# Will this change to a Trainium2 kernel pass its check?

The kernel runs 3 model parts in a row (gemma270, modernb, openelm) on the 8 cores of one Trainium2 chip. It is written with Tile and Bass and kept as a source tree under src/, which a build step joins into one file. The check builds it, runs it in the instruction-level simulator with the race detector on, and compares the outputs with a reference. The source before the change passes.

## The change

~~~diff
--- a/src/common/stream.py
+++ b/src/common/stream.py
@@ -1,3 +1,4 @@
+from src.common.order import after
 START = 6
 ROW = 640
 class Stream:
@@ -8,11 +9,12 @@
         self.count, self.ring = 0, START
         self.held, self.sent = [], []
         self.waiting, self.live = [], {}
-    def aside(self, queue, name, tile, pieces):
+    def aside(self, queue, name, tile, pieces, behind=()):
         sem = self.core.tc.alloc_semaphore(name)
-        with self.core.tc.tile_critical(name=name, done={(sem, 16 * len(pieces)): [tile]}):
+        with self.core.tc.tile_critical(name=name, done={(sem, 16 * len(pieces)): [tile]}) as section:
             for place, src in pieces:
                 queue.dma_start(out=tile[place] if isinstance(place, tuple) else place, in_=src).then_inc(sem, 16)
+        after(self.core, section, *behind)
     def under_way(self, n):
         self.ring = n
     def into(self, tile, pieces):
--- a/src/gemma270/front.py
+++ b/src/gemma270/front.py
@@ -1,9 +1,9 @@
 from src.common.arena import view
-from src.common.hw import ACT
+from src.common.hw import ACT, ALU
 from src.common.matmul import cols
 from src.common.pipe import Pipe
 from src.gemma270.attend import BANK_KEYS
-from src.gemma270.config import A, B, DIM, EPS, GROUPS, HEAD
+from src.gemma270.config import A, B, DIM, EPS, G_A, G_A2, G_KN, GAINS, HEAD
 from src.gemma270.project import norm_tiles
 from src.gemma270.qkv import KeysValues, Queries, go
 TILES = (0, 1, 2), (3, 4)
@@ -45,6 +45,17 @@
             out, src = self.core.tile(name), view(self.banks[2], 4, ROWS)[:, 2 * j : 2 * j + 2, :].rearrange("p s i -> p i s")
             emit = lambda: self.nc.vector.tensor_copy(out[:].rearrange("p (i s) -> p i s", s=2), src)
             self.pipe.dve(emit, writes=[out], banks=[2])
+    def gain_columns(self):
+        out, rows, gains, v = self.banks[7][:, 256 : 256 + GAINS], self.core.tile("gain_rows"), self.core.tile("gains"), self.nc.vector
+        emit = lambda: self.nc.tensor.matmul(out, rows[:], self.ident[0:GAINS, 0:GAINS], start=True, stop=True)
+        self.pipe.pe(emit, reads=[rows, self.ident], banks=[7])
+        self.pipe.dve(lambda: v.tensor_copy(gains[:, 0:GAINS], out), writes=[gains], banks=[7])
+        def scale():
+            for first, count, scale, shift in ((G_A, 10, DIM**0.5, DIM**0.5), (G_KN, 4, HEAD**0.5, 0.0), (G_A2, 30, DIM**0.5, DIM**0.5)):
+                cut = gains[:, first : first + count]
+                done = v.tensor_scalar(cut, cut, scale, shift, ALU.mult, ALU.add)
+            return done
+        self.pipe.dve(scale, reads=[gains], writes=[gains], single=False)
     def fill(self, n):
         self.pipe.fill(self.banks[SPARE], SPARE, n)
     def run(self):
@@ -53,6 +64,7 @@
             for half in range(2):
                 self.turn_tokens(half)
                 self.columns(half, A)
+            self.gain_columns()
             self.fill(1)
             a.square(), a.scale()
             a.add_up()
@@ -64,7 +76,6 @@
             self.fill(2)
             a.norm()
             a.project_keys()
-            go(pipe, "g.go")
             self.angles()
             b.add_up()
             a.key_square(), a.turn()
@@ -72,6 +83,7 @@
             a.project_values()
             a.key_rstd(), a.combine()
             a.key(), a.value()
+            go(pipe, "g.go")
             b.scale(), b.rstd(), b.norm()
             self.fill(3)
             b.project_keys(), b.project_values()
--- a/src/gemma270/stretches.py
+++ b/src/gemma270/stretches.py
@@ -90,13 +90,16 @@
         kv.key_rstd()
         att.place(1, True)
         kv.combine()
-        go(pipe, "g.go2")
         out.project()
         kv.key()
+        go(pipe, "g.go2")
         kv.value()
         q.project(pipe, 0)
-        finish(out, between=lambda: (q.square(pipe, 0), q.project(pipe, 1), q.square(pipe, 1), pipe.fill(sums, 1, 4)))
-    return pipe.anchors, q
+        turns = [step for part in range(2) for step in q.turn(pipe, part)]
+        finish(out, between=lambda: (turns[0](), q.square(pipe, 0), q.project(pipe, 1), q.square(pipe, 1), pipe.fill(sums, 1, 4)))
+        for step in turns[1:]:
+            step()
+    return pipe.anchors
 class WideAttention(Attention):
     def __init__(self, pipe, i, wide, two, mix):
         places = {4: (wide, 0, 0), 3: (two, 0, 4), 2: (wide, 0, 0)}
@@ -185,13 +188,6 @@
         kv.value()
         q.square(pipe, 0)
     return pipe.anchors, q
-def turn_queries(core, q):
-    pipe = Pipe(core, "g1.turnB")
-    q.adopt(pipe)
-    with pipe.section():
-        for part in range(len(q.places)):
-            for step in q.turn(pipe, part):
-                step()
 def behind_a(core, ffn):
     pipe = Pipe(core, "g1.behindA")
     wide, two = pipe.bank(0, [3 * BANK_KEYS]), pipe.bank(4, [2 * BANK_KEYS])
--- a/src/schedule.py
+++ b/src/schedule.py
@@ -47,9 +47,6 @@
         stream.aside(nc.gpsimd, name, *load)
     weights = g_plan.weights(core.ins, 0)
     stream.queue([x, weights[0], turn, *weights[1:3]])
-    consts.gain_columns(core, gains, 0, g_config.GAINS)
-    root = 640.0**0.5
-    scale_gains(core, [(g_config.G_A, 10, root, root), (g_config.G_KN, 4, 16.0, 0.0), (g_config.G_A2, 30, root, root)])
 def late_tables(core):
     consts.gain_columns(core, core.tile("gain_rows2"), g_config.GAINS, 88)
     scale_gains(core, [(m_config.G_A, 24, 768.0**0.5, 0.0), (o_config.G_M, 12, 1536.0**0.5, 0.0), (o_config.G_KN, 1, 8.0, 0.0)])
@@ -57,7 +54,7 @@
     m_load.key_positions(core)
     m_load.to_columns(core)
     m_load.mask(core)
-PAUSE = 11
+PAUSE = 13
 def gemma(core):
     ex = g_qkv.exchange(core, 0)
     end, queries = g_front.front(core)
@@ -65,7 +62,8 @@
         sent = g_qkv.send(core, 0, g, ex)
     ex.close()
     rows = core.tile("gain_rows2")
-    core.stream.aside(core.nc.gpsimd, "late_gains", rows, consts.gain_pieces(rows, g_config.GAINS, m_config.gain_rows(core.ins) + o_config.gain_rows(core.ins)))
+    pieces = consts.gain_pieces(rows, g_config.GAINS, m_config.gain_rows(core.ins) + o_config.gain_rows(core.ins))
+    core.stream.aside(core.nc.gpsimd, "late_gains", rows, pieces, [sent])
     core.stream.under_way(3)
     core.stream.hold(core.tile("g.go"))
     core.stream.queue([*g_plan.weights(core.ins, 0)[3:], *g_plan.weights(core.ins, 1)[:PAUSE]])
@@ -86,7 +84,7 @@
     core.stream.release(*g_plan.gated_weights(0))
     return ffn, ex
 def second_layer(core, before, ex):
-    _, q = stretches.behind_b(core, 1, before)
+    stretches.behind_b(core, 1, before)
     sent = g_qkv.send(core, 1, B, ex)
     ex.close()
     core.stream.hold(core.tile("g.go2"))
@@ -94,7 +92,6 @@
     core.stream.under_way(2)
     core.stream.queue([*m_plan.weights(core.ins), o_plan.cache(core)[0]])
     core.stream.release("g1.w_k", "g1.w_v", "g1.w_q")
-    stretches.turn_queries(core, q)
     a, b = Ffn(core, 1, A), Ffn(core, 1, B)
     stretches.behind_a(core, a)
     core.stream.release("g1.w_o")
~~~

## Review

The diff moves gain_columns and its scaling from src/schedule.py into the front's Pipe, delays two go calls, raises PAUSE to 13 and puts late_gains behind the last send. How does src/schedule.py load gains, scale them, and order the holds, queues and releases around these hunks?

~~~text
$ cat -n src/schedule.py | sed -n '1,80p'
1	from src.common import consts, core as core_module
2	from src.common.arena import Arena, Buf
3	from src.common.exchange import arrived
4	from src.common.hw import BF16, F32
5	from src.common.order import behind
6	from src.common.stream import Stream
7	from src.gemma270 import config as g_config, front as g_front, load as g_load, output as g_output, plan as g_plan, qkv as g_qkv, stretches
8	from src.gemma270.config import A, B
9	from src.gemma270.ffn import Ffn
10	from src.gemma270.last import Last
11	from src.modernb import attend as m_attend, config as m_config, ffn as m_ffn, load as m_load, plan as m_plan, qkv as m_qkv
12	from src.openelm import attend as o_attend, cache as o_cache, config as o_config, ffn as o_ffn, output as o_output, plan as o_plan, project as o_project, qkv as o_qkv
13	STAGES = ["load"] + g_plan.STAGES[:3] + ["late"] + g_plan.STAGES[3:]
14	STAGES += ["o.cache", "m.qkv", "m.att", "m.out", "m.ffn", "o.qkv", "o.att", "o.out", "o.ffn", "end"]
15	def buffers():
16	    shared = [
17	        Buf("tables", [168], F32, "load", "late"),
18	        Buf("gain_rows", [128], BF16, "load", "load", parts=48),
19	        Buf("gain_rows2", [128], BF16, "load", "late", parts=40),
20	        Buf("gains", [88], F32, "load", "end"),
21	        Buf("ident", [128], BF16, "load", "end"),
22	        Buf("ones", [128], BF16, "load", "end"),
23	        Buf("zeros", [512], BF16, "load", "end"),
24	        Buf("head_ones", [128], BF16, "load", "end"),
25	        Buf("turn", [128], BF16, "late", "end"),
26	        Buf("owner", [40], BF16, "late", "end"),
27	        Buf("mine", [8], F32, "load", "end"),
28	        Buf("where", [2], F32, "load", "late"),
29	        Buf("eps", [8], F32, "load", "end"),
30	    ]
31	    return shared + g_plan.buffers() + m_plan.buffers() + o_plan.buffers()
32	def scale_gains(core, parts):
33	    g = core.tile("gains")
34	    for first, count, scale, shift in parts:
35	        consts.affine(core, g[:, first : first + count], g[:, first : first + count], scale, shift)
36	def begin(core):
37	    core.act.want("Exp")
38	    consts.make(core)
39	    core.warm.start(8)
40	    g_load.key_positions(core)
41	    x, turn = g_load.loads(core)
42	    stream, nc = core.stream, core.nc
43	    gains = core.tile("gain_rows")
44	    stream.aside(nc.scalar, "gains", gains, consts.gain_pieces(gains, 0, g_config.gain_rows(core.ins)))
45	    consts.where(core)
46	    for name, load in (("angles", m_load.loads(core)), ("tables", consts.table_load(core)), ("mine", consts.mine_load(core))):
47	        stream.aside(nc.gpsimd, name, *load)
48	    weights = g_plan.weights(core.ins, 0)
49	    stream.queue([x, weights[0], turn, *weights[1:3]])
50	    consts.gain_columns(core, gains, 0, g_config.GAINS)
51	    root = 640.0**0.5
52	    scale_gains(core, [(g_config.G_A, 10, root, root), (g_config.G_KN, 4, 16.0, 0.0), (g_config.G_A2, 30, root, root)])
53	def late_tables(core):
54	    consts.gain_columns(core, core.tile("gain_rows2"), g_config.GAINS, 88)
55	    scale_gains(core, [(m_config.G_A, 24, 768.0**0.5, 0.0), (o_config.G_M, 12, 1536.0**0.5, 0.0), (o_config.G_KN, 1, 8.0, 0.0)])
56	    consts.unpack_tables(core)
57	    m_load.key_positions(core)
58	    m_load.to_columns(core)
59	    m_load.mask(core)
60	PAUSE = 11
61	def gemma(core):
62	    ex = g_qkv.exchange(core, 0)
63	    end, queries = g_front.front(core)
64	    for g in (A, B):
65	        sent = g_qkv.send(core, 0, g, ex)
66	    ex.close()
67	    rows = core.tile("gain_rows2")
68	    core.stream.aside(core.nc.gpsimd, "late_gains", rows, consts.gain_pieces(rows, g_config.GAINS, m_config.gain_rows(core.ins) + o_config.gain_rows(core.ins)))
69	    core.stream.under_way(3)
70	    core.stream.hold(core.tile("g.go"))
71	    core.stream.queue([*g_plan.weights(core.ins, 0)[3:], *g_plan.weights(core.ins, 1)[:PAUSE]])
72	    core.stream.release("g0.w_k", "g0.w_v", "g0.w_q")
73	    with behind(core, *end, sent):
74	        g_load.mask(core)
75	    return second_layer(core, *first_layer(core, queries))
76	def first_layer(core, queries):
77	    stretches.first(core, queries)
78	    end = stretches.attend_b(core)
79	    with behind(core, *end):
80	        late_tables(core)
~~~

Line 18 keeps gain_rows only from load to load, while the diff now reads it inside the front; line 44 loads it on the scalar queue, and lines 70-72 order hold, queue and release. Following g_plan from line 31: which stages do src/gemma270/plan.py buffers take, and which might share the bytes of gain_rows?

~~~text
$ cat -n src/gemma270/plan.py | sed -n '1,80p'
1	from src.common.arena import Buf
2	from src.common.hw import BF16, F32, I32
3	from src.common.stream import rows_of
4	from src.gemma270.config import A, DIM_TILES, GROUPS, HIDDEN_TILES, LAYERS, TOKENS
5	STAGES = ["g0.front", "g0.first", "g0.attendB", "g0.ffnA", "g0.behindA", "g0.ffnB", "g1.behindB", "g1.behindA", "g1.ffnB", "g1.postB"]
6	ATTEND = [("g0.first", "g0.attendB"), ("g1.behindB", "g1.behindA")]
7	HOME = [("g0.first", "g0.behindA"), ("g1.behindB", "g1.behindA")]
8	MADE = [("g0.front", "g0.front"), ("g0.behindA", "g1.behindB")]
9	FFN = [("g0.ffnA", "g0.ffnB"), ("g1.behindA", "g1.ffnB")]
10	NEXT = dict(zip(STAGES, STAGES[1:]))
11	def buffers():
12	    n = TOKENS
13	    b = [
14	        Buf("g.x_rows", [2, 640], BF16, "load", "g0.front", parts=80),
15	        Buf("g.turn_rows", [2, 2, 128], BF16, "load", "g0.front", parts=80),
16	        Buf("g.cos", [n], F32, "load", "g1.behindA"),
17	        Buf("g.sin", [n], F32, "load", "g1.behindA"),
18	        Buf("g.key_pos", [256], I32, "load", "g0.front"),
19	        Buf("g.mask", [256], BF16, "load", "g1.behindA"),
20	        *(Buf(name, [1], F32, "load", "end") for name in ("g.go", "g.go2")),
21	        Buf("g.last_sq", [DIM_TILES, 64], BF16, "g1.ffnB", "g1.postB"),
22	        Buf("g.last_z", [DIM_TILES, 64], F32, "g1.ffnB", "g1.postB"),
23	        Buf("g.last_old", [DIM_TILES, 64], F32, "g1.ffnB", "g1.postB"),
24	        Buf("g.last_log", [64], F32, "g1.ffnB", "g1.postB"),
25	        Buf("g.last_r", [64], F32, "g1.ffnB", "g1.postB"),
26	        *(Buf(f"g.work_{x}Q", [512], F32, "g0.front", "g0.first") for x in "ab"),
27	    ]
28	    for g in GROUPS:
29	        b += [Buf(f"g.work_{x}{g.tag}", [2, g.size], F32, "g0.front", "g0.front") for x in "ab"]
30	        b.append(Buf("g.x" + g.tag, [DIM_TILES, g.size], F32, "load", "m.qkv"))
31	        b.append(Buf("g.y" + g.tag, [DIM_TILES, g.size], BF16, "m.qkv", "m.qkv"))
32	        b.append(Buf("g.y_rows" + g.tag, [2, 640], BF16, "m.qkv", "end", parts=g.size // 2))
33	    for i in range(LAYERS):
34	        for k, g in enumerate(GROUPS):
35	            s, t, m = f"g{i}.", g.tag, g.size
36	            made, att, home, ffn = MADE[i][k], ATTEND[i][k], HOME[i][k], FFN[i][k]
37	            b += [
38	                Buf(s + "h" + t, [DIM_TILES, m], BF16, made, made),
39	                Buf(s + "k" + t, [2, m], BF16, made, home),
40	                Buf(s + "v" + t, [256], BF16, made, home, parts=m),
41	                Buf(s + "q" + t, [2, g.blocks, 4, 32], BF16, made, home),
42	                Buf(s + "qsq" + t, [2, g.blocks, 4, 32], BF16, made, home),
43	                Buf(s + "rq" + t, [g.blocks], F32, att, home),
44	                Buf(s + "keys" + t, [8, 2, m], BF16, "g0.ffnA" if i else "load", "g1.postB" if i else "g0.attendB"),
45	                Buf(s + "vals" + t, [g.key_tiles, 256], BF16, "g0.ffnA" if i else "load", "g1.postB" if i else "g0.attendB"),
46	                Buf(s + "mix" + t, [2, 4, m], BF16, att, home),
47	                Buf(s + "h2" + t, [DIM_TILES, m], BF16, home, ffn),
48	                Buf(s + "r2" + t, [m], F32, home, ffn),
49	                Buf(s + "eps2" + t, [m], F32, home, "m.qkv" if i else NEXT[ffn]),
50	                Buf(s + "hid" + t, [HIDDEN_TILES, m], BF16, ffn, NEXT[ffn]),
51	            ]
52	    return b
53	def weights(ins, i):
54	    w = lambda name: ins[f"gemma270_{name}"][i]
55	    s = f"g{i}."
56	    loads = [
57	        (s + "w_k", rows_of(w("w_k"), 5), [5, 256]),
58	        (s + "w_v", rows_of(w("w_v"), 5), [5, 256]),
59	        (s + "w_q", rows_of(w("w_q"), 5), [5, 1024]),
60	        (s + "w_o", rows_of(w("w_o"), 8), [8, 640]),
61	    ]
62	    for c in range(4):
63	        cols = slice(512 * c, 512 * c + 512)
64	        loads.append((f"{s}w_gate{c}", rows_of(w("w_gate")[:, cols], 5), [5, 512]))
65	        loads.append((f"{s}w_up{c}", rows_of(w("w_up")[:, cols], 5), [5, 512]))
66	        loads.append((f"{s}w_down{c}", rows_of(w("w_down")[cols, :], 4), [4, 640]))
67	    return loads
68	def gated_weights(i):
69	    return [f"g{i}.w_{kind}{c}" for c in range(4) for kind in ("gate", "up", "down")]
~~~

Lines 8, 26, 29 and 38-42 let work, h, k, v, q and qsq tiles begin in g0.front, while gain_rows ends at load, so its 256 bytes per partition may pass to one of them: hazard one. Where does the tree define placement, the aside sections, `after`, Pipe and `gain_columns` named in the diff?

~~~text
$ grep -rnE '(class |def )(Arena|Buf|Pipe|after|behind|go|tile|place|pe|dve|act|section|adopt|turn|turn_queries|turn_columns|gain_columns|gain_pieces|hold|release|aside|send|view|alloc_banks|anchors|finish|exchange)\b|tile_critical|gain_rows|ROTATE|def layout|first_fit' src
src/modernb/config.py:10:def gain_rows(ins):
src/modernb/output.py:5:def turn(core):
src/modernb/output.py:10:def send(core, ps):
src/modernb/attend.py:43:    def turn(self, a):
src/modernb/qkv.py:9:def exchange(core):
src/modernb/qkv.py:18:    def view(self, place, half):
src/modernb/qkv.py:99:def send(core, ex):
src/schedule.py:18:        Buf("gain_rows", [128], BF16, "load", "load", parts=48),
src/schedule.py:19:        Buf("gain_rows2", [128], BF16, "load", "late", parts=40),
src/schedule.py:43:    gains = core.tile("gain_rows")
src/schedule.py:44:    stream.aside(nc.scalar, "gains", gains, consts.gain_pieces(gains, 0, g_config.gain_rows(core.ins)))
src/schedule.py:54:    consts.gain_columns(core, core.tile("gain_rows2"), g_config.GAINS, 88)
src/schedule.py:67:    rows = core.tile("gain_rows2")
src/schedule.py:68:    core.stream.aside(core.nc.gpsimd, "late_gains", rows, consts.gain_pieces(rows, g_config.GAINS, m_config.gain_rows(core.ins) + o_config.gain_rows(core.ins)))
src/common/to_first.py:9:def send(cc, a, b, out, src, sem):
src/common/arena.py:4:class Buf:
src/common/arena.py:28:class Arena:
src/common/arena.py:40:    def tile(self, name):
src/common/arena.py:64:def view(tile, *dims, parts=P, start=0):
src/common/pipe.py:5:class Pipe:
src/common/pipe.py:27:    def adopt(self, tile, banks):
src/common/pipe.py:32:    def section(self, func=None, behind=()):
src/common/pipe.py:34:        with core.tc.tile_critical(name=self.name, done=done) as section:
src/common/pipe.py:103:    def pe(self, emit, reads=(), banks=()):
src/common/pipe.py:112:    def dve(self, emit, reads=(), writes=(), banks=(), **how):
src/common/pipe.py:114:    def act(self, emit, reads=(), writes=(), banks=(), **how):
src/common/core.py:11:    def tile(self, name):
src/common/gated.py:24:    def view(self, t, k, j):
src/common/stream.py:11:    def aside(self, queue, name, tile, pieces):
src/common/stream.py:13:        with self.core.tc.tile_critical(name=name, done={(sem, 16 * len(pieces)): [tile]}):
src/common/stream.py:23:        with self.core.tc.tile_critical(name=f"load{self.count}", done={(sem, 16 * len(pieces)): [tile, *self.held, *self.sent]}):
src/common/stream.py:39:    def release(self, *names):
src/common/stream.py:50:    def hold(self, *tiles):
src/common/order.py:6:def after(core, later, *earlier):
src/common/order.py:14:def behind(core, *earlier):
src/common/consts.py:51:def gain_pieces(tile, first, rows):
src/common/consts.py:61:def gain_columns(core, rows, first, last):
src/gemma270/stretches.py:7:def finish(out, before=lambda: None, between=lambda: None):
src/gemma270/stretches.py:188:def turn_queries(core, q):
src/gemma270/config.py:26:def gain_rows(ins):
(57 lines in all)
~~~

The result put Arena and its tile at src/common/arena.py:28 and :40, sections at src/common/pipe.py:32 and release and hold at src/common/stream.py:39 and :50. First for hazard one: does Arena place tiles by stage so that gain_rows is given away at g0.front, and does anything check or order the two tenants?

~~~text
$ cat -n src/common/arena.py | sed -n '1,70p'
1	from src.common.hw import BANK_BYTES, BANK_F32, BF16, F32, P, width
2	SBUF_BYTES = 207 * 1024
3	SCRATCH_BYTES = 30 * 1024
4	class Buf:
5	    def __init__(self, name, shape, dtype, first, last, parts=P):
6	        self.name, self.shape, self.dtype, self.first, self.last, self.parts = name, list(shape), dtype, first, last, parts
7	        size = width(dtype)
8	        for n in shape:
9	            size *= n
10	        self.bytes = -(-size // 32) * 32
11	        self.offset = None
12	def lay_out(bufs, stages):
13	    order = {s: i for i, s in enumerate(stages)}
14	    top, done = 0, []
15	    for b in sorted(bufs, key=lambda b: -b.bytes):
16	        lo, hi = order[b.first], order[b.last]
17	        assert lo <= hi, b.name
18	        near = sorted((d for d in done if order[d.first] <= hi and order[d.last] >= lo), key=lambda d: d.offset)
19	        at = 0
20	        for d in near:
21	            if at + b.bytes <= d.offset:
22	                break
23	            at = max(at, d.offset + d.bytes)
24	        b.offset = at
25	        done.append(b)
26	        top = max(top, at + b.bytes)
27	    return top
28	class Arena:
29	    def __init__(self, tc, stack, bufs, stages):
30	        self.bufs = {b.name: b for b in bufs}
31	        assert len(self.bufs) == len(bufs)
32	        self.fixed = lay_out(bufs, stages)
33	        self.ring_bytes = (SBUF_BYTES - SCRATCH_BYTES - self.fixed) // 64 * 64
34	        assert self.ring_bytes > 0
35	        self.sbuf = stack.enter_context(tc.sbuf_pool(name="arena", bufs=1))
36	        self.psum = stack.enter_context(tc.psum_pool(name="banks", bufs=1))
37	        self.at = 0
38	        self.count = 0
39	        self.tiles = {}
40	    def tile(self, name):
41	        if name not in self.tiles:
42	            b = self.bufs[name]
43	            self.tiles[name] = self.sbuf.tile([b.parts, *b.shape], b.dtype, name=f"a_{b.name}", tag=f"a_{b.name}", offset=b.offset)
44	        return self.tiles[name]
45	    def chunk(self, name, shape, dtype=BF16, parts=P):
46	        at, self.at = self.last_chunk = self.next_chunk(shape, dtype)
47	        return self.sbuf.tile([parts, *shape], dtype, name=f"w_{name}", tag=f"w_{name}", offset=self.fixed + at)
48	    def next_chunk(self, shape, dtype=BF16):
49	        size = width(dtype)
50	        for n in shape:
51	            size *= n
52	        size = -(-size // 64) * 64
53	        at = self.at if self.at + size <= self.ring_bytes else 0
54	        return at, at + size
55	    def bank(self, first, shape, dtype=F32, parts=P):
56	        size = width(dtype)
57	        for n in shape:
58	            size *= n
59	        banks = -(-size // BANK_BYTES)
60	        assert first + banks <= 8
61	        self.count += 1
62	        whole = self.psum.tile([P, banks * BANK_F32 * 4 // width(dtype)], dtype, name=f"b{first}_{self.count}", tag=f"b{first}_{self.count}", offset=first * BANK_BYTES)
63	        return whole
64	def view(tile, *dims, parts=P, start=0):
65	    n = 1
66	    for d in dims:
67	        n *= d
68	    flat = tile[0:parts, start : start + n]
69	    if len(dims) == 1:
70	        return flat
~~~

Placement of gain_rows is in src/common/arena.py:12-27. The other side of hazard one is src/common/pipe.py:5, where the moved gain work now runs. How do Pipe's section, pe, dve and act derive waits between the engines, and which tiles does a section declare to Tile?

~~~text
$ cat -n src/common/pipe.py | sed -n '1,80p'
1	from contextlib import contextmanager
2	from src.common.hw import BANK_BYTES, BANK_F32, F32, width
3	from src.common.order import after
4	PE, DVE, ACTE = "pe", "dve", "act"
5	class Pipe:
6	    def __init__(self, core, name):
7	        self.core, self.name = core, name
8	        nc = core.nc
9	        self.engines = {PE: nc.tensor, DVE: nc.vector, ACTE: nc.scalar}
10	        if core.pipe_sems is None:
11	            core.pipe_sems = {e: core.tc.alloc_semaphore(f"pipe_{e}") for e in self.engines}
12	        self.sem = core.pipe_sems
13	        self.count = dict.fromkeys(self.engines, 0)
14	        self.seen = {e: dict.fromkeys(self.engines, 0) for e in self.engines}
15	        self.knew = {}
16	        self.parts = {}
17	        self.bank_users = {}
18	        self.bank_tiles = {}
19	        self.used = {}
20	        self.anchors = []
21	    def bank(self, first, shape, dtype=F32):
22	        tile = self.core.arena.bank(first, shape, dtype)
23	        size = width(dtype)
24	        for n in shape:
25	            size *= n
26	        return self.adopt(tile, range(first, first + -(-size // BANK_BYTES)))
27	    def adopt(self, tile, banks):
28	        for b in banks:
29	            self.bank_tiles.setdefault(b, []).append(tile)
30	        return tile
31	    @contextmanager
32	    def section(self, func=None, behind=()):
33	        core, done = self.core, {}
34	        with core.tc.tile_critical(name=self.name, done=done) as section:
35	            if func is not None:
36	                core.act.enter(section, func)
37	            yield
38	            for tile, steps in self.used.values():
39	                for e, n in steps.items():
40	                    done.setdefault((self.sem[e], n), []).append(tile)
41	            for e, n in self.count.items():
42	                if n:
43	                    done.setdefault((self.sem[e], n), [])
44	        after(core, section, *behind)
45	        nc = core.nc
46	        self.anchors = [nc.tensor.nop(), nc.vector.nop(), nc.scalar.nop()]
47	        for x in self.anchors:
48	            after(core, x, section)
49	    def cells(self, item):
50	        tile, part = item if isinstance(item, tuple) else (item, None)
51	        mine = self.parts.setdefault(id(tile), {})
52	        cell = mine.setdefault(part, [None, {}])
53	        return tile, cell, list(mine.values()) if part is None else [cell] + ([mine[None]] if None in mine else [])
54	    def needs(self, e, reads, writes, banks):
55	        out = {}
56	        def want(f, n):
57	            if n > self.seen[e][f]:
58	                out[f] = max(out.get(f, 0), n)
59	        for x in reads:
60	            for writer, _ in self.cells(x)[2]:
61	                if writer and (writer[0] != e or e != PE):
62	                    want(*writer)
63	        for x in writes:
64	            for writer, readers in self.cells(x)[2]:
65	                for f, n in [*([writer] if writer else []), *readers.items()]:
66	                    if f != e or e != PE:
67	                        want(f, n)
68	        for b in banks:
69	            for f, n in self.bank_users.get(b, {}).items():
70	                if f != e:
71	                    want(f, n)
72	        covered = lambda f, n: any(g != f and self.knew[g, m].get(f, 0) >= n for g, m in out.items())
73	        return {f: n for f, n in out.items() if not covered(f, n)}
74	    def step(self, e, emit, reads=(), writes=(), banks=(), single=True):
75	        engine = self.engines[e]
76	        needs = sorted(self.needs(e, reads, writes, banks).items())
77	        for f, n in needs:
78	            for g, m in {**self.knew[f, n], f: n}.items():
79	                self.seen[e][g] = max(self.seen[e][g], m)
80	        carried = needs.pop() if needs and single and e != PE else None
~~~

arena.py lines 12-27 place by falling size and let a tile share bytes once the stage spans part; line 43 makes each tile at its offset when first asked for. pipe.py line 34 is one critical section, and lines 54-73 show waits by tile and bank. In src/gemma270/front.py, which tiles and bank 7 uses surround gain_columns, go and the section?

~~~text
$ cat -n src/gemma270/front.py | sed -n '8,87p'
8	from src.gemma270.qkv import KeysValues, Queries, go
9	TILES = (0, 1, 2), (3, 4)
10	ROWS = 80
11	SPARE = 6
12	class Front:
13	    def __init__(self, core):
14	        self.core, self.nc = core, core.nc
15	        pipe = self.pipe = Pipe(core, "g0.front")
16	        for eps in (DIM * EPS, HEAD * EPS):
17	            core.eps(eps)
18	        self.banks = b = [pipe.bank(i, [BANK_KEYS]) for i in range(8)]
19	        at = lambda i, column=0: (b[i], column, i)
20	        work = lambda g: [core.tile(f"g.work_{x}{g.tag}") for x in "ab"]
21	        self.a = KeysValues(pipe, 0, A, at(3), at(4), at(5), at(3, 64), norm_tiles(core, A.size), work(A))
22	        self.b = KeysValues(pipe, 0, B, at(7), at(6), at(5, 256), at(7, 96), norm_tiles(core, B.size), work(B))
23	        both = [core.tile(f"g.work_{x}Q") for x in "ab"]
24	        self.qa = Queries(core, 0, A, [(b[0], 0)], both)
25	        self.qb = Queries(core, 0, B, [(b[1], 1), (b[2], 2)], both)
26	        self.x_rows, self.turn_rows, self.ident = (core.tile(t) for t in ("g.x_rows", "g.turn_rows", "ident"))
27	    def transposes(self, bank, tile, blocks):
28	        out = view(self.banks[bank], len(blocks), ROWS)
29	        def emit():
30	            for i, block in enumerate(blocks):
31	                done = self.nc.tensor.matmul(out[:, i, :], block, self.ident[0:ROWS, 0:ROWS], start=True, stop=True)
32	            return done
33	        self.pipe.pe(emit, reads=[tile, self.ident], banks=[bank])
34	    def turn_tokens(self, half):
35	        self.transposes(half, self.x_rows, [self.x_rows[:, s, cols(k)] for k in TILES[half] for s in range(2)])
36	    def columns(self, half, g):
37	        tiles, x = TILES[half], self.core.tile("g.x" + g.tag)
38	        src = view(self.banks[half], 2 * len(tiles), ROWS).rearrange("p (k s) i -> p k i s", s=2)[:, :, g.first // 2 : (g.first + g.size) // 2, :]
39	        dst = x[:, tiles[0] : tiles[-1] + 1, :].rearrange("p k (i s) -> p k i s", s=2)
40	        self.pipe.dve(lambda: self.nc.vector.tensor_copy(dst, src), writes=[(x, half)], banks=[half])
41	    def turn_angles(self):
42	        self.transposes(2, self.turn_rows, [self.turn_rows[:, j, s, :] for j in range(2) for s in range(2)])
43	    def angles(self):
44	        for j, name in enumerate(("g.cos", "g.sin")):
45	            out, src = self.core.tile(name), view(self.banks[2], 4, ROWS)[:, 2 * j : 2 * j + 2, :].rearrange("p s i -> p i s")
46	            emit = lambda: self.nc.vector.tensor_copy(out[:].rearrange("p (i s) -> p i s", s=2), src)
47	            self.pipe.dve(emit, writes=[out], banks=[2])
48	    def fill(self, n):
49	        self.pipe.fill(self.banks[SPARE], SPARE, n)
50	    def run(self):
51	        a, b, qa, pipe = self.a, self.b, self.qa, self.pipe
52	        with pipe.section(ACT.Exp):
53	            for half in range(2):
54	                self.turn_tokens(half)
55	                self.columns(half, A)
56	            self.fill(1)
57	            a.square(), a.scale()
58	            a.add_up()
59	            a.rstd()
60	            for half in range(2):
61	                self.columns(half, B)
62	            self.turn_angles()
63	            b.square()
64	            self.fill(2)
65	            a.norm()
66	            a.project_keys()
67	            go(pipe, "g.go")
68	            self.angles()
69	            b.add_up()
70	            a.key_square(), a.turn()
71	            a.key_add_up()
72	            a.project_values()
73	            a.key_rstd(), a.combine()
74	            a.key(), a.value()
75	            b.scale(), b.rstd(), b.norm()
76	            self.fill(3)
77	            b.project_keys(), b.project_values()
78	            b.key_square(), b.turn()
79	            b.key_add_up()
80	            b.key_rstd(), b.combine()
81	            b.key(), b.value()
82	            qa.project(pipe, 0)
83	            for step in qa.turn(pipe, 0):
84	                step()
85	            qa.square(pipe, 0)
86	            self.qb.project(pipe, 0)
87	            self.qb.project(pipe, 1)
~~~

front.py as printed does not use gain_rows; core.tile at lines 20, 23 and 26 fetches tiles before the section, so the work_ tiles bear on hazard one. Hazard two is a gains reader in the pipe lacking reads=[gains]; hazard three the go moved after a.value. In src/gemma270/qkv.py, who reads gains?

~~~text
$ cat -n src/gemma270/qkv.py | sed -n '50,129p'
50	    def key_add_up(self):
51	        def emit():
52	            for e in range(2):
53	                done = self.nc.tensor.matmul(self.key_sum_view, self.ones[:], self.sq[:, e, :], start=e == 0, stop=e == 1)
54	            return done
55	        self.pipe.pe(emit, reads=[self.sq, self.ones], banks=[self.key_sum_bank])
56	    def key_rstd(self):
57	        act, eps = self.nc.scalar, self.core.eps(HEAD * EPS)
58	        self.pipe.act(lambda: act.activation(self.log[:], self.key_sum_view, ACT.Ln, bias=eps), reads=[self.core.tile("eps")], writes=[self.log], banks=[self.key_sum_bank])
59	        self.pipe.act(lambda: act.activation(self.r[:], self.log[:], ACT.Exp, scale=-0.5), reads=[self.log], writes=[self.r])
60	    def turn(self):
61	        x, (cos, sin) = self.key_view, (t[:, self.g.cols] for t in self.tables)
62	        half = lambda t: lambda e: t[:, e, :]
63	        emit = lambda: rope.turned_pair(self.nc.vector, half(self.a), half(self.b), half(x), *self.key_gains, cos, sin)
64	        self.pipe.dve(emit, reads=[*self.tables, self.gains], writes=[self.a, self.b], banks=[self.key_bank], single=False)
65	    def combine(self):
66	        def emit():
67	            for e, op in enumerate((ALU.subtract, ALU.add)):
68	                done = self.nc.vector.tensor_tensor(self.a[:, e, :], self.a[:, e, :], self.b[:, e, :], op)
69	            return done
70	        self.pipe.dve(emit, reads=[self.a, self.b], writes=[self.a], single=False)
71	    def key(self):
72	        emit = lambda: self.nc.vector.tensor_tensor(self.k[:], self.a[:], self.r[:].unsqueeze(1).to_broadcast([P, 2, self.g.size]), ALU.mult)
73	        self.pipe.dve(emit, reads=[self.a, self.r], writes=[self.k])
74	    def value(self):
75	        self.pipe.act(lambda: self.nc.scalar.copy(self.v[:], self.value_view), writes=[self.v], banks=[self.value_bank])
76	def send(core, i, g, ex):
77	    s = f"g{i}."
78	    k, v, all_keys, all_vals = (core.tile(s + t + g.tag) for t in ("k", "v", "keys", "vals"))
79	    ex.gather(all_keys[:].rearrange("p r e n -> p r (e n)"), k[:].rearrange("p e n -> p (e n)"), "R p f -> S p R f", all_keys)
80	    return ex.gather(all_vals[:], v[:], "R (j i) e -> S (R i) j e", all_vals, i=16)
81	class Queries:
82	    def __init__(self, core, i, g, places, work=None):
83	        s = f"g{i}."
84	        self.core, self.g, self.places, self.heads, self.work = core, g, places, 4 // len(places), work
85	        self.h, self.q, self.sq = (core.tile(s + t + g.tag) for t in ("h", "q", "qsq"))
86	        self.weight, self.tables, self.gains = core.stream[s + "w_q"], (core.tile("g.cos"), core.tile("g.sin")), gain_pair(core, G_QN, i)
87	    def view(self, j):
88	        return self.places[j][0][:, 0 : self.heads * 2 * self.g.size].rearrange("p (h e n) -> p h e n", h=self.heads, e=2)
89	    def rows(self, t, j, e):
90	        return t[:, e, :, j * self.heads : (j + 1) * self.heads, :].rearrange("p b h q -> p h b q")
91	    def adopt(self, pipe):
92	        for tile, bank in self.places:
93	            pipe.adopt(tile, [bank])
94	    def project(self, pipe, j, heads=None):
95	        def emit():
96	            for a in heads or range(self.heads):
97	                for e in range(2):
98	                    done = project(self.core, self.view(j)[:, a, e, :], self.weight, cols(2 * (j * self.heads + a) + e), self.h, DIM_TILES)
99	            return done
100	        pipe.pe(emit, reads=[self.h, self.weight], banks=[self.places[j][1]])
101	    def square(self, pipe, j):
102	        def emit():
103	            for e in range(2):
104	                done = self.core.nc.scalar.activation(self.rows(self.sq, j, e), self.view(j)[:, :, e, :].rearrange("p h (b q) -> p h b q", q=32), ACT.Square)
105	            return done
106	        pipe.act(emit, writes=[(self.sq, j)], banks=[self.places[j][1]], single=False)
107	    def turn(self, pipe, j):
108	        v, x, bank, n, heads = self.core.nc.vector, self.view(j), self.places[j][1], self.g.size, self.heads
109	        tables, gains, reads = (t[:, self.g.cols] for t in self.tables), self.gains, [*self.tables, self.core.tile("gains")]
110	        cos, sin = (t.unsqueeze(1).to_broadcast([P, heads, n]) for t in tables)
111	        if self.work:
112	            tiles = self.work
113	            a, b = (t[:, 0 : heads * 2 * n].rearrange("p (h e n) -> p h e n", h=heads, e=2) for t in tiles)
114	        else:
115	            tiles = a, b = [self.core.tmp(t, [P, heads, 2, n], F32) for t in ("work_a", "work_b")]
116	        def products(out, tile, swap, table):
117	            def emit():
118	                for e in range(2):
119	                    f = 1 - e if swap else e
120	                    done = v.scalar_tensor_tensor(out[:, :, e, :], x[:, :, f, :], gains[f], table, ALU.mult, ALU.mult)
121	                return done
122	            pipe.dve(emit, reads=reads, writes=[tile], banks=[bank], single=False)
123	        def combine():
124	            def emit():
125	                for e, op in enumerate((ALU.subtract, ALU.add)):
126	                    split = lambda t: t[:, :, e, :].rearrange("p h (b q) -> p h b q", q=32)
127	                    done = v.tensor_tensor(self.rows(self.q, j, e), split(a), split(b), op)
128	                return done
129	            pipe.dve(emit, reads=tiles, writes=[(self.q, j)], single=False)
~~~

qkv.py line 64 declares gains for DVE turn; lines 109-115 show Queries.turn making scratch work_a and work_b tiles where none are passed. For hazard one, plan.py line 26 gives work_aQ 2048 bytes from g0.front, and front.py line 23 makes it before the pipe reads gain_rows. What does lib do when a placed tile overlaps an older tile still read later?

~~~text
$ grep -rnE 'overlap|released|use.after|deadlock|older tile|fixed offset|stale' lib/concourse
(library or docs, not printed)
~~~

lib/concourse/tile_scheduler.py lines 95-185 deal with reporting a deadlock and did not show what overlap of placed tiles does. Hazard one stays open: arena.py line 43 passes an offset, and front.py line 23 makes work_aQ first. What do the docs say of tiles placed by offset, slots, and critical sections?

~~~text
$ grep -rnE 'offset=|same bytes|same slot|shar(e|es|ing) .*(bytes|slot|memory)|waits? for .*(slot|tile|release)|critical.*(tile|slot)|tile.*critical|deadlock' docs
(library or docs, not printed)
~~~

docs/trainium-docs/programming-models/02-tile.md lines 48, 62 and 118 answered: overlapping placed tiles are allowed with waits, but an instruction with one tenant as input and the other as output fails the build with a deadlock; a critical section is raw inside. The front section would do both. Which tiles are live at load, and what sizes set gain_rows' offset?

~~~text
$ grep -rnE '"load"|TOKENS =|GROUPS =|^A, ?B|^A =|^B =|Group\(|key_tiles|DIM_TILES =|def norm_tiles|def tmp|GAINS =' src
src/modernb/config.py:1:TOKENS = 64
src/modernb/config.py:3:DIM_TILES = 6
src/modernb/plan.py:9:        Buf("m.turn_raw", [2, 32], BF16, "load", "late", parts=n),
src/schedule.py:13:STAGES = ["load"] + g_plan.STAGES[:3] + ["late"] + g_plan.STAGES[3:]
src/schedule.py:17:        Buf("tables", [168], F32, "load", "late"),
src/schedule.py:18:        Buf("gain_rows", [128], BF16, "load", "load", parts=48),
src/schedule.py:19:        Buf("gain_rows2", [128], BF16, "load", "late", parts=40),
src/schedule.py:20:        Buf("gains", [88], F32, "load", "end"),
src/schedule.py:21:        Buf("ident", [128], BF16, "load", "end"),
src/schedule.py:22:        Buf("ones", [128], BF16, "load", "end"),
src/schedule.py:23:        Buf("zeros", [512], BF16, "load", "end"),
src/schedule.py:24:        Buf("head_ones", [128], BF16, "load", "end"),
src/schedule.py:27:        Buf("mine", [8], F32, "load", "end"),
src/schedule.py:28:        Buf("where", [2], F32, "load", "late"),
src/schedule.py:29:        Buf("eps", [8], F32, "load", "end"),
src/common/core.py:13:    def tmp(self, tag, shape, dtype, bufs=2):
src/gemma270/config.py:2:DIM_TILES = 5
src/gemma270/config.py:8:TOKENS = 160
src/gemma270/config.py:15:        self.key_tiles = size // 16
src/gemma270/config.py:18:A = Group("A", 0, 64, 4, out=3, sums=3, queries=(6,))
src/gemma270/config.py:19:B = Group("B", 64, 96, 2, out=2, sums=1, queries=(6, 2))
src/gemma270/config.py:20:GROUPS = (A, B)
src/gemma270/config.py:29:GAINS = 48
src/gemma270/project.py:11:def norm_tiles(core, n):
src/gemma270/plan.py:14:        Buf("g.x_rows", [2, 640], BF16, "load", "g0.front", parts=80),
src/gemma270/plan.py:15:        Buf("g.turn_rows", [2, 2, 128], BF16, "load", "g0.front", parts=80),
src/gemma270/plan.py:16:        Buf("g.cos", [n], F32, "load", "g1.behindA"),
src/gemma270/plan.py:17:        Buf("g.sin", [n], F32, "load", "g1.behindA"),
src/gemma270/plan.py:18:        Buf("g.key_pos", [256], I32, "load", "g0.front"),
src/gemma270/plan.py:19:        Buf("g.mask", [256], BF16, "load", "g1.behindA"),
src/gemma270/plan.py:20:        *(Buf(name, [1], F32, "load", "end") for name in ("g.go", "g.go2")),
src/gemma270/plan.py:30:        b.append(Buf("g.x" + g.tag, [DIM_TILES, g.size], F32, "load", "m.qkv"))
src/gemma270/plan.py:44:                Buf(s + "keys" + t, [8, 2, m], BF16, "g0.ffnA" if i else "load", "g1.postB" if i else "g0.attendB"),
src/gemma270/plan.py:45:                Buf(s + "vals" + t, [g.key_tiles, 256], BF16, "g0.ffnA" if i else "load", "g1.postB" if i else "g0.attendB"),
src/gemma270/attend.py:7:    return (A, j) if j < A.key_tiles else (B, j - A.key_tiles)
src/openelm/config.py:3:DIM_TILES = 12
~~~

The sizes make keysB 3072, valsB 3072 and x_rows 2560 bytes, so work_aQ and gain_rows both likely land at 8704: hazard one likely fires. core.py line 13 gives tmp two slots by default. Hazard four, from qkv.py line 115: does behind_b in src/gemma270/stretches.py use these scratch tags before the moved Queries.turn?

~~~text
$ cat -n src/gemma270/stretches.py | sed -n '38,102p'
38	            step()
39	        for b in (1, 0):
40	            att.finish(b, False)
41	        out.project()
42	        finish(out, lambda: pipe.fill(one, 4, 2), lambda: pipe.fill(one, 4, 9))
43	    return pipe.anchors
44	def behind_b(core, i, ffn):
45	    pipe = Pipe(core, f"g{i}.behindB")
46	    sums, y, one, two, mix = (pipe.bank(b, [BANK_KEYS]) for b in (1, 3, 4, 5, 6))
47	    att = Attention(pipe, i, A, {1: (one, 0, 4), 0: (two, 0, 5)}, (0, 7), [(mix, 0, 6), (y, 0, 3)], (y, 508, 3))
48	    tiles = norm_tiles(core, B.size)
49	    res = ffn.residual(pipe, (sums, 0, 1), tiles)
50	    kv = KeysValues(pipe, i, B, (sums, 128, 1), (one, 0, 4), (ffn.bank, 0, 2), (sums, 256, 1), tiles)
51	    out = Output(pipe, i, A, (y, 0, 3), (two, 0, 5), norm_tiles(core, A.size))
52	    q = Queries(core, i, B, [(mix, 6), (one, 4)])
53	    with pipe.section(ACT.Exp):
54	        res.square()
55	        att.rows()
56	        att.scores(1)
57	        res.add_up()
58	        att.scores(0)
59	        pipe.fill(y, 3, 2)
60	        att.top(1)
61	        res.take()
62	        att.shift(1)
63	        res.scale()
64	        res.rstd()
65	        res.norm()
66	        att.exponentials(1)
67	        att.normalize(1)
68	        att.turn(1)
69	        res.add()
70	        pipe.fill(y, 3, 2)
71	        kv.square()
72	        att.copy(1, 0)
73	        att.top(0), att.shift(0)
74	        att.copy(1, 1)
75	        kv.scale()
76	        att.exponentials(0)
77	        kv.add_up()
78	        kv.rstd()
79	        att.mix(1)
80	        att.normalize(0)
81	        att.turn(0)
82	        kv.norm()
83	        att.copy(0, 0), att.copy(0, 1)
84	        kv.project()
85	        att.mix(0)
86	        kv.key_square()
87	        att.place(0, False)
88	        kv.key_add_up()
89	        kv.turn()
90	        kv.key_rstd()
91	        att.place(1, True)
92	        kv.combine()
93	        go(pipe, "g.go2")
94	        out.project()
95	        kv.key()
96	        kv.value()
97	        q.project(pipe, 0)
98	        finish(out, between=lambda: (q.square(pipe, 0), q.project(pipe, 1), q.square(pipe, 1), pipe.fill(sums, 1, 4)))
99	    return pipe.anchors, q
100	class WideAttention(Attention):
101	    def __init__(self, pipe, i, wide, two, mix):
102	        places = {4: (wide, 0, 0), 3: (two, 0, 4), 2: (wide, 0, 0)}
~~~

Hazard four also needs the allocation inside KeysValues, and hazard two the readers of gains in scale, both likely above the printed part of src/gemma270/qkv.py. Which work tiles does KeysValues take when no work is passed, what does go do, and do scale and norm declare gains?

~~~text
$ cat -n src/gemma270/qkv.py | sed -n '1,49p'
1	from src.common import rope
2	from src.common.arena import view
3	from src.common.exchange import Exchange
4	from src.common.hw import ACT, ALU, F32, P
5	from src.common.matmul import chain, cols, project
6	from src.gemma270.config import DIM_TILES, EPS, G_A, G_KN, G_QN, GROUPS, HEAD
7	from src.gemma270.project import Norm
8	def gain_pair(core, first, i):
9	    return core.gain(first + 2 * i), core.gain(first + 2 * i + 1)
10	def exchange(core, i):
11	    return Exchange(core, [core.tile(f"g{i}.{t}{g.tag}") for g in GROUPS for t in ("keys", "vals")], 4)
12	def go(pipe, name):
13	    flag = pipe.core.tile(name)
14	    pipe.dve(lambda: pipe.core.nc.vector.memset(flag[:], 0.0), writes=[flag])
15	class KeysValues(Norm):
16	    def __init__(self, pipe, i, g, sums, key, value, key_sums, tiles, work=None):
17	        super().__init__(pipe, g, sums, tiles)
18	        core, s, n = self.core, f"g{i}.", g.size
19	        self.first_gain = G_A + 5 * i
20	        self.x, self.h, self.k, self.v = (core.tile(t + g.tag) for t in ("g.x", s + "h", s + "k", s + "v"))
21	        self.weights = core.stream[s + "w_k"], core.stream[s + "w_v"]
22	        self.key_view, self.key_bank = view(key[0], 2, n, start=key[1]), key[2]
23	        self.value_view, self.value_bank = value[0][0:n, value[1] : value[1] + HEAD], value[2]
24	        self.key_sum_view, self.key_sum_bank = key_sums[0][:, key_sums[1] : key_sums[1] + n], key_sums[2]
25	        self.tables = core.tile("g.cos"), core.tile("g.sin")
26	        self.key_gains = gain_pair(core, G_KN, i)
27	        self.a, self.b = work or [core.tmp("work_b", [P, 2, n], F32) for _ in range(2)]
28	    def square(self):
29	        self.squares(self.x[:], reads=[self.x])
30	    def scale(self):
31	        self.times(self.z[:], self.z, self.x[:], self.first_gain, reads=[self.x])
32	    def rstd(self):
33	        self.factors()
34	    def norm(self):
35	        self.scaled(self.h)
36	    def project_keys(self):
37	        def emit():
38	            for e in range(2):
39	                done = project(self.core, self.key_view[:, e, :], self.weights[0], cols(e), self.h, DIM_TILES)
40	            return done
41	        self.pipe.pe(emit, reads=[self.h, self.weights[0]], banks=[self.key_bank])
42	    def project_values(self):
43	        emit = lambda: chain(self.core, self.value_view, [(self.h[:, d, :], self.weights[1][:, d, :]) for d in range(DIM_TILES)])
44	        self.pipe.pe(emit, reads=[self.h, self.weights[1]], banks=[self.value_bank])
45	    def project(self):
46	        self.project_keys(), self.project_values()
47	    def key_square(self):
48	        sq = self.sq[:, 0:2, :]
49	        self.pipe.act(lambda: self.nc.scalar.activation(sq, self.key_view, ACT.Square), writes=[self.sq], banks=[self.key_bank])
~~~

Answers: qkv.py line 27 takes two work_b scratch tiles, core.py line 13 defaults to two slots, and stretches.py lines 50-53 put KeysValues in the section that Queries.turn now joins; lines 12-14 make go a DVE memset. What finish holds, and whether scale and norm declare gains, was not shown. Does the changed kernel deadlock on a shared slot or shared bytes?

## Verdict

1. The change moves the gain_rows read into the g0.front section and Queries.turn into the g1.behindB section.
2. gain_rows ends at load (schedule.py:18). By arena.py:12-27, keysB 3072, valsB 3072 and x_rows 2560 bytes precede g.work_aQ, so work_aQ and gain_rows both likely start at 8704. Formerly the read stood before the section, so Tile could order it. Now one section reads gain_rows and writes work_aQ (front.py:23, qkv.py:109-122). 02-tile.md says that an instruction with one tenant as input and the other as output fails the build with a deadlock; a section is likely held to the same rule.
3. KeysValues without work takes two work_b tiles (qkv.py:27); core.py:13 defaults to two slots. Each of two Queries.turn parts takes another work_b (qkv.py:115). Formerly turn_queries had its own section. Now the third and fourth likely wait for tiles that the same section uses: a second likely deadlock.
4. Bank 7: pipe.py:68-71 orders users of a bank across engines. gains: turn declares its reads (qkv.py:64, 109); scale and norm go through Norm, which was not read, so this is open.
5. go is a later DVE memset (qkv.py:12-14). PAUSE, hold, release and late_gains behind the send were not followed into stream.py or order.py, so they stay open.
6. The overlaps of steps 2 and 3 weigh most: the build likely stops on a cycle.

Forecast: deadlock.

## The check

~~~text
tile_stack_gemma270_modernb_openelm.py: 47 modules, 2430 lines
E   concourse.bass_interp.DeadlockException: Deadlock detected!
E   Tile a_g0.r2A_654 (needed by I-5705, InstRemoteWaitInc from src/common/pipe.py:34) is waiting for a slot of tag 'a_g0.r2A' (without tag= or offset=, a tile's tag is its name) of pool 'arena' (bufs=1); live tiles on the bytes of that tag's free slots: a_g0.hB_223.
E   Tile rstd_652 (needed by I-5692, InstRemoteWaitInc from src/common/pipe.py:34) is waiting for a slot of tag 'rstd' (without tag= or offset=, a tile's tag is its name) of pool 'scratch' (bufs=2); all of that tag's slots are held by rstd_206, rstd_219.
E   Tile sq_649 (needed by I-5694, InstRemoteWaitInc from src/common/pipe.py:34) is waiting for a slot of tag 'sq' (without tag= or offset=, a tile's tag is its name) of pool 'scratch' (bufs=2); all of that tag's slots are held by sq_203, sq_216.
E   Tile rstd_ln_651 (needed by I-5704, InstRemoteWaitInc from src/common/pipe.py:34) is waiting for a slot of tag 'rstd_ln' (without tag= or offset=, a tile's tag is its name) of pool 'scratch' (bufs=2); all of that tag's slots are held by rstd_ln_205, rstd_ln_218.
E   Tile b6_13_639 (needed by I-5689, InstRemoteWaitInc from src/common/pipe.py:34) is waiting for a slot of tag 'b6_13' (without tag= or offset=, a tile's tag is its name) of pool 'banks' (bufs=1); live tiles on the bytes of that tag's free slots: b6_8_201.
E   Tile a_g0.eps2A_655 (needed by I-5711, InstRemoteWaitInc from src/common/pipe.py:34) is waiting for a slot of tag 'a_g0.eps2A' (without tag= or offset=, a tile's tag is its name) of pool 'arena' (bufs=1); live tiles on the bytes of that tag's free slots: a_g.work_aB_220, a_g0.hB_223.
E   Tile b5_12_638 (needed by I-5698, InstRemoteWaitInc from src/common/pipe.py:34) is waiting for a slot of tag 'b5_12' (without tag= or offset=, a tile's tag is its name) of pool 'banks' (bufs=1); live tiles on the bytes of that tag's free slots: b5_7_200.
E   Tile b3_10_636 (needed by I-5691, InstRemoteWaitInc from src/common/pipe.py:34) is waiting for a slot of tag 'b3_10' (without tag= or offset=, a tile's tag is its name) of pool 'banks' (bufs=1); live tiles on the bytes of that tag's free slots: b3_5_198.
E   Tile a_g0.h2A_653 (needed by I-5710, InstRemoteWaitInc from src/common/pipe.py:34) is waiting for a slot of tag 'a_g0.h2A' (without tag= or offset=, a tile's tag is its name) of pool 'arena' (bufs=1); live tiles on the bytes of that tag's free slots: a_g0.hB_223.
E   Tile b0_14_640 (needed by I-5685, InstRemoteWaitInc from src/common/pipe.py:34) is waiting for a slot of tag 'b0_14' (without tag= or offset=, a tile's tag is its name) of pool 'banks' (bufs=1); live tiles on the bytes of that tag's free slots: b0_2_195.
E   Tile b4_11_637 (needed by I-5672, InstRemoteWaitInc from src/common/pipe.py:34) is waiting for a slot of tag 'b4_11' (without tag= or offset=, a tile's tag is its name) of pool 'banks' (bufs=1); live tiles on the bytes of that tag's free slots: b4_6_199.
E   Tile work_a_650 (needed by I-5708, InstRemoteWaitInc from src/common/pipe.py:34) is waiting for a slot of tag 'work_a' (without tag= or offset=, a tile's tag is its name) of pool 'scratch' (bufs=2); all of that tag's slots are held by work_a_204, work_a_217.
E   Tile g_rows_873 (needed by I-5723, InstRemoteWaitInc from src/common/pipe.py:34) is waiting for a slot of tag 'g_rows' (without tag= or offset=, a tile's tag is its name) of pool 'scratch' (bufs=1); all of that tag's slots are held by g_rows_658.
E   Tile turned_867 (needed by I-5734, InstRemoteWaitInc from src/common/pipe.py:34) is waiting for a slot of tag 'turned' (without tag= or offset=, a tile's tag is its name) of pool 'scratch' (bufs=2); all of that tag's slots are held by turned_644, turned_645.
E   Tile a_g0.rqB_869 (needed by I-5726, InstRemoteWaitInc from src/common/pipe.py:34) is waiting for a slot of tag 'a_g0.rqB' (without tag= or offset=, a tile's tag is its name) of pool 'arena' (bufs=1); live tiles on the bytes of that tag's free slots: a_g.work_aB_220.
E   Tile probs_865 (needed by I-5725, InstRemoteWaitInc from src/common/pipe.py:34) is waiting for a slot of tag 'probs' (without tag= or offset=, a tile's tag is its name) of pool 'scratch' (bufs=2); all of that tag's slots are held by probs_642, probs_643.
E   Tile a_g0.mixB_870 (needed by I-5738, InstRemoteWaitInc from src/common/pipe.py:34) is waiting for a slot of tag 'a_g0.mixB' (without tag= or offset=, a tile's tag is its name) of pool 'arena' (bufs=1); live tiles on the bytes of that tag's free slots: a_g0.qA_228, a_g0.qsqA_229.
E   Tile a_g1.h2B_2342 (needed by I-6020, InstRemoteWaitInc from src/common/pipe.py:34) is waiting for a slot of tag 'a_g1.h2B' (without tag= or offset=, a tile's tag is its name) of pool 'arena' (bufs=1); live tiles on the bytes of that tag's free slots: a_g0.vA_213, a_g0.vB_225.
E   Tile a_g.last_log_2875 (needed by I-6060, InstRemoteWaitInc from src/common/pipe.py:34) is waiting for a slot of tag 'a_g.last_log' (without tag= or offset=, a tile's tag is its name) of pool 'arena' (bufs=1); live tiles on the bytes of that tag's free slots: a_g.work_bA_208.
E   Tile a_g.last_z_2873 (needed by I-6067, InstRemoteWaitInc from src/common/pipe.py:34) is waiting for a slot of tag 'a_g.last_z' (without tag= or offset=, a tile's tag is its name) of pool 'arena' (bufs=1); live tiles on the bytes of that tag's free slots: a_g.cos_214, a_g.sin_215.
E   Tile a_m.k_3257 (needed by I-6137, InstRemoteWaitInc from src/common/pipe.py:34) is waiting for a slot of tag 'a_m.k' (without tag= or offset=, a tile's tag is its name) of pool 'arena' (bufs=1); live tiles on the bytes of that tag's free slots: a_g.last_sq_2872.
E   Tile w_g1.w_up1_619 (needed by I-5656, InstRemoteWaitInc from src/common/stream.py:25) is waiting for a slot of tag 'w_g1.w_up1' (without tag= or offset=, a tile's tag is its name) of pool 'arena' (bufs=1); live tiles on the bytes of that tag's free slots: w_g0.w_k_164, w_g0.w_v_174.
E   Tile w_g1.w_down1_624 (needed by I-5661, InstRemoteWaitInc from src/common/stream.py:25) is waiting for a slot of tag 'w_g1.w_down1' (without tag= or offset=, a tile's tag is its name) of pool 'arena' (bufs=1); live tiles on the bytes of that tag's free slots: w_g0.w_q_179.
E   Tile w_g1.w_gate2_629 (needed by I-5666, InstRemoteWaitInc from src/common/stream.py:25) is waiting for a slot of tag 'w_g1.w_gate2' (without tag= or offset=, a tile's tag is its name) of pool 'arena' (bufs=1); live tiles on the bytes of that tag's free slots: w_g0.w_q_179.
E   Tile w_g1.w_up2_1597 (needed by I-5828, InstRemoteWaitInc from src/common/stream.py:25) is waiting for a slot of tag 'w_g1.w_up2' (without tag= or offset=, a tile's tag is its name) of pool 'arena' (bufs=1); live tiles on the bytes of that tag's free slots: w_g0.w_o_512.
E   Tile w_g1.w_down2_1602 (needed by I-5833, InstRemoteWaitInc from src/common/stream.py:25) is waiting for a slot of tag 'w_g1.w_down2' (without tag=
~~~

## Finding the cause

The build stopped on slots: many tiles wait for g0.front tiles such as a_g0.hB_223 and scratch rstd_206, so the front section likely never started; the printed text breaks off. No line yet names gain_rows or work_aQ. Does check.log name gain_rows, work_, front, work_b or a go flag, or an instruction held?

~~~text
$ grep -rnE 'gain_rows|work_aQ|work_bQ|work_b_|Q_2|g0\.front|stuck|behindB|InstCritical|waiting to start|a_g\.go' check.log
13917:Core 0 deadlocked waiting for tile slot work_b_1620 (space=SB, bytes=262144, tag=Some("work_b_scratch_101")) in instruction I-5855
13927:Core 0 deadlocked waiting for tile slot a_g.work_aQ_226 (space=SB, bytes=262144, tag=Some("a_g.work_aQ_arena_95")) in instruction I-5534
14780:I-135: ACT DMACopy out=[sym_ap(a_gain_rows_132)] in=[sym_ap(gemma270_g_a)] queue=qActDynamicHW mode=Copy oob_is_err=True cce_op=AluOpType.bypass single_packet=False ant_dge_precooked=True  update:S[gains]+=16 layer=timed_kernel
14781:I-136: ACT DMACopy out=[sym_ap(a_gain_rows_132)] in=[sym_ap(gemma270_g_qn)] queue=qActDynamicHW mode=Copy oob_is_err=True cce_op=AluOpType.bypass single_packet=False ant_dge_precooked=True  update:S[gains]+=16 layer=timed_kernel
14782:I-137: ACT DMACopy out=[sym_ap(a_gain_rows_132)] in=[sym_ap(gemma270_g_kn)] queue=qActDynamicHW mode=Copy oob_is_err=True cce_op=AluOpType.bypass single_packet=False ant_dge_precooked=True  update:S[gains]+=16 layer=timed_kernel
14783:I-138: ACT DMACopy out=[sym_ap(a_gain_rows_132)] in=[sym_ap(gemma270_g_a2)] queue=qActDynamicHW mode=Copy oob_is_err=True cce_op=AluOpType.bypass single_packet=False ant_dge_precooked=True  update:S[gains]+=16 layer=timed_kernel
14784:I-139: ACT DMACopy out=[sym_ap(a_gain_rows_132)] in=[sym_ap(gemma270_g_m)] queue=qActDynamicHW mode=Copy oob_is_err=True cce_op=AluOpType.bypass single_packet=False ant_dge_precooked=True  update:S[gains]+=16 layer=timed_kernel
14785:I-140: ACT DMACopy out=[sym_ap(a_gain_rows_132)] in=[sym_ap(gemma270_g_m2)] queue=qActDynamicHW mode=Copy oob_is_err=True cce_op=AluOpType.bypass single_packet=False ant_dge_precooked=True  update:S[gains]+=16 layer=timed_kernel
14827:I-246:  PE Matmult out=[sym_ap(b7_9_202)] in=[sym_ap(a_ident_108), sym_ap(a_gain_rows_132)] start_tensor_calc=True stop_tensor_calc=True tile_size=(64, 128) tile_position=(0, 0)  update:S[pipe_pe]++1 layer=timed_kernel
14897:I-317: DVE Memset out=[sym_ap(a_g.go_316)] mode=Const constant=0  update:S[pipe_dve]++1 layer=timed_kernel
14980:I-400: DVE TensorScalarPtr out=[sym_ap(a_g.work_aQ_226)] in=[sym_ap(b0_2_195), sym_ap(a_gains_209), sym_ap(a_g.cos_214)] op0=AluOpType.mult reverse0=False op1=AluOpType.mult reverse1=False apply_transpose=False is_tensor_scalar_addr=False is_scalar_tensor_tensor=True is_tensor_tensor_scan=False negate_second_outp
14981:I-401: DVE TensorScalarPtr out=[sym_ap(a_g.work_aQ_226)] in=[sym_ap(b0_2_195), sym_ap(a_gains_209), sym_ap(a_g.cos_214)] op0=AluOpType.mult reverse0=False op1=AluOpType.mult reverse1=False apply_transpose=False is_tensor_scalar_addr=False is_scalar_tensor_tensor=True is_tensor_tensor_scan=False negate_second_outp
14982:I-402: DVE TensorScalarPtr out=[sym_ap(a_g.work_bQ_227)] in=[sym_ap(b0_2_195), sym_ap(a_gains_209), sym_ap(a_g.sin_215)] op0=AluOpType.mult reverse0=False op1=AluOpType.mult reverse1=False apply_transpose=False is_tensor_scalar_addr=False is_scalar_tensor_tensor=True is_tensor_tensor_scan=False negate_second_outp
[cut]
~~~

check.log lines 13917 and 13927 name work_b_1620 and g.work_aQ_226 as waiting, and the matmul at line 14827 reads gain_rows_132. The first risk likely fired; which section needs work_b_1620 is not shown. From the diff's stream hunk and PAUSE: does src/common/stream.py reveal another wait that the patch must respect when the ring or fixed arena size moves?

~~~text
$ cat -n src/common/stream.py | sed -n '1,75p'
1	from src.common.order import after
2	START = 6
3	ROW = 640
4	class Stream:
5	    def __init__(self, core):
6	        self.core = core
7	        self.tiles = {}
8	        self.sems = [core.tc.alloc_semaphore(f"load{i}") for i in range(START)]
9	        self.count, self.ring = 0, START
10	        self.held, self.sent = [], []
11	        self.waiting, self.live = [], {}
12	    def aside(self, queue, name, tile, pieces, behind=()):
13	        sem = self.core.tc.alloc_semaphore(name)
14	        with self.core.tc.tile_critical(name=name, done={(sem, 16 * len(pieces)): [tile]}) as section:
15	            for place, src in pieces:
16	                queue.dma_start(out=tile[place] if isinstance(place, tuple) else place, in_=src).then_inc(sem, 16)
17	        after(self.core, section, *behind)
18	    def under_way(self, n):
19	        self.ring = n
20	    def into(self, tile, pieces):
21	        nc = self.core.nc
22	        pieces = [cut for place, src in pieces for cut in short_rows(tile[place], src)]
23	        sem = self.sems[self.count % self.ring]
24	        self.count += 1
25	        with self.core.tc.tile_critical(name=f"load{self.count}", done={(sem, 16 * len(pieces)): [tile, *self.held, *self.sent]}):
26	            if self.held:
27	                nc.sync.keepalive_nop([nc.sync.lower_ap(t[:]) for t in self.held])
28	            if self.sent:
29	                nc.sync.clobber_nop([nc.sync.lower_ap(t[:]) for t in self.sent])
30	            self.held, self.sent = [], []
31	            for dst, src in pieces:
32	                nc.sync.dma_start(out=dst, in_=src).then_inc(sem, 16)
33	    def load(self, name, source, shape, parts=128):
34	        t = self.core.arena.chunk(name, shape, parts=parts)
35	        self.live[name] = self.core.arena.last_chunk
36	        self.into(t, source if isinstance(source, list) else [((slice(0, parts),), source)])
37	        self.tiles[name] = t
38	    def queue(self, loads):
39	        self.waiting += loads
40	        self.pump()
41	    def release(self, *names):
42	        for name in names:
43	            del self.live[name]
44	        self.pump()
45	    def pump(self):
46	        while self.waiting and (len(self.waiting[0]) == 2 or self.free(self.waiting[0][2])):
47	            x = self.waiting.pop(0)
48	            self.into(*x) if len(x) == 2 else self.load(*x)
49	    def free(self, shape):
50	        lo, hi = self.core.arena.next_chunk(shape)
51	        return all(hi <= a or b <= lo for a, b in self.live.values())
52	    def hold(self, *tiles):
53	        self.held += tiles
54	    def hold_sent(self, *tiles):
55	        self.sent += tiles
56	    def __getitem__(self, name):
57	        return self.tiles[name]
58	def short_rows(dst, src):
59	    n = src.shape[-1]
60	    size = next(n // k for k in range(1, n + 1) if n % k == 0 and n // k <= ROW)
61	    at = lambda t, c: t[(*[slice(None)] * (len(t.shape) - 1), slice(c, c + size))]
62	    return [(at(dst, c), at(src, c)) for c in range(0, n, size)]
63	def rows_of(ap, tiles):
64	    return ap.rearrange("(k p) n -> p k n", k=tiles)
~~~

check.log showed work_b_1620 held back. The patch may give Queries in behind_b work tiles of their own. Which lines of src take scratch work_a or work_b, and which callers build Queries or pass work?

~~~text
$ grep -rnE 'work_[abx]|work_\{|Queries\(|\btmp\(|behind_b\(|turn_queries|norm_tiles\(' src
src/modernb/norm.py:10:        self.c, self.z, self.sq = core.tmp("work_b", SHAPE, F32), core.tmp("work_a", SHAPE, F32), core.tmp("sq", SHAPE, BF16)
src/modernb/norm.py:11:        self.log, self.r = core.tmp("rstd_ln", [P, TOKENS], F32), core.tmp("rstd", [P, TOKENS], F32)
src/modernb/attend.py:18:        self.p = [core.tmp("probs", [P, 512], BF16) for _ in range(2)]
src/modernb/attend.py:19:        self.pt = [core.tmp("turned", [P, KEY_TILES, P], BF16) for _ in range(2)]
src/modernb/attend.py:20:        self.stats = core.tmp("m_stats", [P, 3, PAIRS], F32, 1)
src/modernb/qkv.py:17:        self.raw = core.tmp("m_raw", [P, DIM_TILES, TOKENS], BF16)
src/modernb/qkv.py:52:        self.a, self.b = [core.tmp("m_a", PART, F32, 2) for _ in range(2)], [core.tmp("m_b", PART, F32, 2) for _ in range(2)]
src/schedule.py:87:    stretches.behind_b(core, 1, before)
src/common/core.py:13:    def tmp(self, tag, shape, dtype, bufs=2):
src/common/gated.py:21:        self.acts = [core.tmp("act", [P, most, n], BF16) for _ in range(2)]
src/common/gated.py:22:        self.gates = [core.tmp("gate", [P, most, n], F32) for _ in range(2)] if r is not None else []
src/common/softmax.py:4:    tops = core.tmp("tops", [P, 4], F32, 3)
src/common/softmax.py:12:    shift = core.tmp("shift", [P, 1], F32, 3)[0:rows]
src/common/softmax.py:23:    totals = core.tmp("totals", [P, 4], F32, 3)
src/common/softmax.py:24:    inv = core.tmp("inv", [P, 1], F32, 3)
src/common/norms.py:9:    log = core.tmp("rstd_ln", [P, size], F32, bufs)
src/common/norms.py:11:        out = core.tmp(tag, [P, size], F32, bufs)
src/common/norms.py:20:    sq = core.tmp(tag, [P, *shape], BF16)
src/common/norms.py:29:    z = core.tmp("work_a", [P, *shape], F32)
src/gemma270/stretches.py:22:    out = Output(pipe, 0, A, (y, 0, 3), (two, 0, 5), norm_tiles(core, A.size))
src/gemma270/stretches.py:44:def behind_b(core, i, ffn):
src/gemma270/stretches.py:48:    tiles = norm_tiles(core, B.size)
src/gemma270/stretches.py:51:    out = Output(pipe, i, A, (y, 0, 3), (two, 0, 5), norm_tiles(core, A.size))
src/gemma270/stretches.py:52:    q = Queries(core, i, B, [(mix, 6), (one, 4)])
src/gemma270/stretches.py:151:    tiles = norm_tiles(core, A.size)
src/gemma270/stretches.py:153:    out = Output(pipe, 0, B, (y, 0, 2), (sums, 0, 7), norm_tiles(core, B.size))
src/gemma270/stretches.py:155:    q = Queries(core, 1, A, [(ffn.bank, 3)])
src/gemma270/stretches.py:196:    out = Output(pipe, 1, B, (wide, 1024, 2), (two, 800, 5), norm_tiles(core, B.size))
src/gemma270/project.py:11:def norm_tiles(core, n):
src/gemma270/project.py:13:    return core.tmp("sq", shape, BF16), core.tmp("work_a", shape, F32), core.tmp("rstd_ln", [P, n], F32), core.tmp("rstd", [P, n], F32)
src/gemma270/project.py:92:    z = core.tmp("work_a", shape, F32)
src/gemma270/front.py:20:        work = lambda g: [core.tile(f"g.work_{x}{g.tag}") for x in "ab"]
src/gemma270/front.py:21:        self.a = KeysValues(pipe, 0, A, at(3), at(4), at(5), at(3, 64), norm_tiles(core, A.size), work(A))
src/gemma270/front.py:22:        self.b = KeysValues(pipe, 0, B, at(7), at(6), at(5, 256), at(7, 96), norm_tiles(core, B.size), work(B))
src/gemma270/front.py:23:        both = [core.tile(f"g.work_{x}Q") for x in "ab"]
src/gemma270/front.py:24:        self.qa = Queries(core, 0, A, [(b[0], 0)], both)
src/gemma270/front.py:25:        self.qb = Queries(core, 0, B, [(b[1], 1), (b[2], 2)], both)
src/gemma270/plan.py:26:        *(Buf(f"g.work_{x}Q", [512], F32, "g0.front", "g0.first") for x in "ab"),
src/gemma270/plan.py:29:        b += [Buf(f"g.work_{x}{g.tag}", [2, g.size], F32, "g0.front", "g0.front") for x in "ab"]
src/gemma270/attend.py:14:        self.p = [core.tmp("probs", [P, 1280], BF16) for _ in range(2)]
(51 lines in all)
~~~

Along with the scratch users in src, the log may tell which slots stand full. Is any other tile refused that does not merely follow from the two held sections?

~~~text
$ grep -rnE '^Core 0 deadlocked' check.log
13873:Core 0 deadlocked waiting for tile slot a_g0.r2A_654 (space=SB, bytes=32768, tag=Some("a_g0.r2A_arena_95")) in instruction I-5705
13874:Core 0 deadlocked waiting for tile slot rstd_652 (space=SB, bytes=49152, tag=Some("rstd_scratch_101")) in instruction I-5692
13875:Core 0 deadlocked waiting for tile slot sq_649 (space=SB, bytes=122880, tag=Some("sq_scratch_101")) in instruction I-5694
13876:Core 0 deadlocked waiting for tile slot rstd_ln_651 (space=SB, bytes=49152, tag=Some("rstd_ln_scratch_101")) in instruction I-5704
13877:Core 0 deadlocked waiting for tile slot b6_13_639 (space=PSUM, bytes=262144, tag=Some("b6_13_banks_98")) in instruction I-5689
13878:Core 0 deadlocked waiting for tile slot a_g0.eps2A_655 (space=SB, bytes=32768, tag=Some("a_g0.eps2A_arena_95")) in instruction I-5711
13879:Core 0 deadlocked waiting for tile slot b5_12_638 (space=PSUM, bytes=262144, tag=Some("b5_12_banks_98")) in instruction I-5698
13880:Core 0 deadlocked waiting for tile slot b3_10_636 (space=PSUM, bytes=262144, tag=Some("b3_10_banks_98")) in instruction I-5691
13881:Core 0 deadlocked waiting for tile slot a_g0.h2A_653 (space=SB, bytes=81920, tag=Some("a_g0.h2A_arena_95")) in instruction I-5710
13882:Core 0 deadlocked waiting for tile slot b0_14_640 (space=PSUM, bytes=262144, tag=Some("b0_14_banks_98")) in instruction I-5685
13883:Core 0 deadlocked waiting for tile slot b4_11_637 (space=PSUM, bytes=262144, tag=Some("b4_11_banks_98")) in instruction I-5672
13884:Core 0 deadlocked waiting for tile slot work_a_650 (space=SB, bytes=262144, tag=Some("work_a_scratch_101")) in instruction I-5708
13885:Core 0 deadlocked waiting for tile slot g_rows_873 (space=SB, bytes=4096, tag=Some("g_rows_scratch_101")) in instruction I-5723
13886:Core 0 deadlocked waiting for tile slot turned_867 (space=SB, bytes=327680, tag=Some("turned_scratch_101")) in instruction I-5734
13887:Core 0 deadlocked waiting for tile slot a_g0.rqB_869 (space=SB, bytes=4096, tag=Some("a_g0.rqB_arena_95")) in instruction I-5726
13888:Core 0 deadlocked waiting for tile slot probs_865 (space=SB, bytes=327680, tag=Some("probs_scratch_101")) in instruction I-5725
13889:Core 0 deadlocked waiting for tile slot a_g0.mixB_870 (space=SB, bytes=196608, tag=Some("a_g0.mixB_arena_95")) in instruction I-5738
13890:Core 0 deadlocked waiting for tile slot a_g1.h2B_2342 (space=SB, bytes=122880, tag=Some("a_g1.h2B_arena_95")) in instruction I-6020
13891:Core 0 deadlocked waiting for tile slot a_g.last_log_2875 (space=SB, bytes=32768, tag=Some("a_g.last_log_arena_95")) in instruction I-6060
13892:Core 0 deadlocked waiting for tile slot a_g.last_z_2873 (space=SB, bytes=163840, tag=Some("a_g.last_z_arena_95")) in instruction I-6067
13893:Core 0 deadlocked waiting for tile slot a_m.k_3257 (space=SB, bytes=98304, tag=Some("a_m.k_arena_95")) in instruction I-6137
13894:Core 0 deadlocked waiting for tile slot w_g1.w_up1_619 (space=SB, bytes=655360, tag=Some("w_g1.w_up1_arena_95")) in instruction I-5656
[cut]
~~~

project.py line 13 gives norm_tiles a work_a each, called twice in behind_b (lines 48 and 51), so both work_a slots are held before Queries.turn asks; stream.py defers a load whose ring bytes are live. Left open: does Norm in src/gemma270/project.py declare gains for scale, now that the pipe writes gains itself?

~~~text
$ cat -n src/gemma270/project.py | sed -n '1,70p'
1	from src.common import norms
2	from src.common.arena import view
3	from src.common.hw import ACT, ALU, BF16, F32, P
4	from src.common.matmul import chain, cols
5	from src.gemma270.config import DIM, DIM_TILES, EPS, G_A2, G_M, G_M2
6	def output_bank(core, g):
7	    n = g.size
8	    bank = core.arena.bank(g.out_bank, [DIM_TILES * n])
9	    own = g.sum_bank == g.out_bank
10	    return bank, view(bank, DIM_TILES, n), bank[:, DIM_TILES * n : (DIM_TILES + 1) * n] if own else None
11	def norm_tiles(core, n):
12	    shape = [P, DIM_TILES, n]
13	    return core.tmp("sq", shape, BF16), core.tmp("work_a", shape, F32), core.tmp("rstd_ln", [P, n], F32), core.tmp("rstd", [P, n], F32)
14	class Norm:
15	    def __init__(self, pipe, g, sums, tiles):
16	        core = pipe.core
17	        self.pipe, self.core, self.nc, self.g = pipe, core, core.nc, g
18	        self.sq, self.z, self.log, self.r = tiles
19	        self.shape = [P, DIM_TILES, g.size]
20	        self.sum_view, self.sum_bank = sums[0][:, sums[1] : sums[1] + g.size], sums[2]
21	        self.gains, self.ones = core.tile("gains"), core.tile("ones")
22	    def squares(self, x, reads=(), banks=()):
23	        self.pipe.act(lambda: self.nc.scalar.activation(self.sq[:], x, ACT.Square), reads=reads, writes=[self.sq], banks=banks)
24	    def add_up(self):
25	        def emit():
26	            for k in range(DIM_TILES):
27	                done = self.nc.tensor.matmul(self.sum_view, self.ones[:], self.sq[:, k, :], start=k == 0, stop=k == DIM_TILES - 1)
28	            return done
29	        self.pipe.pe(emit, reads=[self.sq, self.ones], banks=[self.sum_bank])
30	    def times(self, out, tile, x, first_gain, reads=(), banks=()):
31	        emit = lambda: self.nc.vector.tensor_tensor(out, x, self.core.gain_block(first_gain, DIM_TILES, self.g.size), ALU.mult)
32	        self.pipe.dve(emit, reads=[self.gains, *reads], writes=[tile], banks=banks)
33	    def factors(self, out=None):
34	        act, out, eps = self.nc.scalar, self.r if out is None else out, self.core.eps(DIM * EPS)
35	        self.pipe.act(lambda: act.activation(self.log[:], self.sum_view, ACT.Ln, bias=eps), reads=[self.core.tile("eps")], writes=[self.log], banks=[self.sum_bank])
36	        self.pipe.act(lambda: act.activation(out[:], self.log[:], ACT.Exp, scale=-0.5), reads=[self.log], writes=[out])
37	    def scaled(self, out):
38	        emit = lambda: self.nc.vector.tensor_tensor(out[:], self.z[:], self.r[:].unsqueeze(1).to_broadcast(self.shape), ALU.mult)
39	        self.pipe.dve(emit, reads=[self.z, self.r], writes=[out])
40	class Residual(Norm):
41	    def __init__(self, pipe, g, y, sums, first_gain, plus, tiles):
42	        super().__init__(pipe, g, sums, tiles)
43	        (self.y, self.bank), self.first_gain, self.plus = y, first_gain, plus
44	        self.x = self.core.tile("g.x" + g.tag)
45	    def square(self):
46	        self.squares(self.y, banks=[self.bank])
47	    def scale(self):
48	        self.times(self.z[:], self.z, self.y, self.first_gain, banks=[self.bank])
49	    def take(self):
50	        emit = lambda: self.nc.vector.tensor_tensor(self.log[:], self.sum_view, self.plus[:], ALU.add)
51	        self.pipe.dve(emit, reads=[self.plus], writes=[self.log], banks=[self.sum_bank])
52	    def rstd(self):
53	        if self.plus is None:
54	            return self.factors()
55	        act = self.nc.scalar
56	        self.pipe.act(lambda: act.activation(self.log[:], self.log[:], ACT.Ln), reads=[self.log], writes=[self.log])
57	        self.pipe.act(lambda: act.activation(self.r[:], self.log[:], ACT.Exp, scale=-0.5), reads=[self.log], writes=[self.r])
58	    def norm(self):
59	        self.scaled(self.z)
60	    def add(self):
61	        self.pipe.dve(lambda: self.nc.vector.tensor_tensor(self.x[:], self.x[:], self.z[:], ALU.add), reads=[self.x, self.z], writes=[self.x])
62	class Output(Residual):
63	    def __init__(self, pipe, i, g, y, sums, tiles):
64	        view_of = view(y[0], DIM_TILES, g.size, start=y[1])
65	        super().__init__(pipe, g, (view_of, y[2]), sums, G_A2 + 5 * i, None, tiles)
66	        s = f"g{i}."
67	        self.second_gain, self.weight = G_M + 5 * i, self.core.stream[s + "w_o"]
68	        self.mix, self.h, self.r2, self.eps2 = (self.core.tile(s + t + g.tag) for t in ("mix", "h2", "r2", "eps2"))
69	    def project(self, tiles=range(DIM_TILES)):
70	        def emit():
~~~

From src/common/core.py line 13, found for tmp: how are tile, gain and tmp made, and can an added arena tile for the second-layer Queries be fetched by name without another change?

~~~text
$ cat -n src/common/core.py | sed -n '1,40p'
1	from src.common.acttable import ActTable
2	from src.common.warm import Warm
3	class Core:
4	    def __init__(self, tc, ins, outs, arena, scratch):
5	        self.tc, self.nc, self.ins, self.outs, self.arena, self.scratch = tc, tc.nc, ins, outs, arena, scratch
6	        self.pid = tc.nc.sync.partition_id()
7	        self.pool_pid = tc.nc.gpsimd.partition_id()
8	        self.columns, self.pipe_sems, self.stores = {}, None, []
9	        self.act = ActTable(self)
10	        self.warm = Warm(self)
11	    def tile(self, name):
12	        return self.arena.tile(name)
13	    def tmp(self, tag, shape, dtype, bufs=2):
14	        return self.scratch.tile(list(shape), dtype, name=tag, tag=tag, bufs=bufs)
15	    def eps(self, value):
16	        if value not in self.columns:
17	            self.columns[value] = len(self.columns)
18	            at = self.columns[value]
19	            self.nc.vector.memset(self.tile("eps")[:, at : at + 1], value)
20	        at = self.columns[value]
21	        return self.tile("eps")[:, at : at + 1]
22	    def gain_block(self, first, tiles, n):
23	        return self.tile("gains")[:, first : first + tiles].unsqueeze(2).to_broadcast([128, tiles, n])
24	    def gain(self, row):
25	        return self.tile("gains")[:, row : row + 1]
~~~

Norm.times declares gains and runs on DVE (project.py lines 31-32), so scale is ordered, and norm's scaled takes z and r only; core.py line 11 fetches arena tiles by name. Shared bytes and full scratch tags remain to be cured. Does the build pass once gain_rows lives through g0.front and the second-layer Queries has arena work tiles?

Two sections likely wait for slots or bytes that their own tiles hold. First, g.work_aQ_226 waits in g0.front (check.log 13927): gain_rows still ends at load (schedule.py:18), so Arena lays it on work_aQ's bytes. The change moved its matmul (I-246) into that section, which also writes work_aQ (I-400), so work_aQ likely waits for a last use of gain_rows that lies in the very section that waits. Second, turning the queries inside g1.behindB makes two work_a and two work_b tiles (qkv.py:115), while KeysValues there already holds both work_b slots (qkv.py:27) and two norm_tiles hold work_a slots (stretches.py:48, 51; project.py:13). The remaining printed waits likely follow from these two sections not starting.

~~~diff
--- a/src/gemma270/plan.py
+++ b/src/gemma270/plan.py
@@ -24,6 +24,7 @@
         Buf("g.last_log", [64], F32, "g1.ffnB", "g1.postB"),
         Buf("g.last_r", [64], F32, "g1.ffnB", "g1.postB"),
         *(Buf(f"g.work_{x}Q", [512], F32, "g0.front", "g0.first") for x in "ab"),
+        *(Buf(f"g1.work_{x}Q", [384], F32, "g1.behindB", "g1.behindB") for x in "ab"),
     ]
     for g in GROUPS:
         b += [Buf(f"g.work_{x}{g.tag}", [2, g.size], F32, "g0.front", "g0.front") for x in "ab"]
--- a/src/gemma270/stretches.py
+++ b/src/gemma270/stretches.py
@@ -49,7 +49,7 @@
     res = ffn.residual(pipe, (sums, 0, 1), tiles)
     kv = KeysValues(pipe, i, B, (sums, 128, 1), (one, 0, 4), (ffn.bank, 0, 2), (sums, 256, 1), tiles)
     out = Output(pipe, i, A, (y, 0, 3), (two, 0, 5), norm_tiles(core, A.size))
-    q = Queries(core, i, B, [(mix, 6), (one, 4)])
+    q = Queries(core, i, B, [(mix, 6), (one, 4)], [core.tile(f"g{i}.work_{x}Q") for x in "ab"])
     with pipe.section(ACT.Exp):
         res.square()
         att.rows()
--- a/src/schedule.py
+++ b/src/schedule.py
@@ -15,7 +15,7 @@
 def buffers():
     shared = [
         Buf("tables", [168], F32, "load", "late"),
-        Buf("gain_rows", [128], BF16, "load", "load", parts=48),
+        Buf("gain_rows", [128], BF16, "load", "g0.front", parts=48),
         Buf("gain_rows2", [128], BF16, "load", "late", parts=40),
         Buf("gains", [88], F32, "load", "end"),
         Buf("ident", [128], BF16, "load", "end"),
~~~

The build likely passes without a slot deadlock, and the outputs likely match the reference. The weakest point is the arena: two more tiles of 1536 bytes and a longer gain_rows could shrink the weight ring, which might move loads or, less likely, block one of them.

~~~text
tile_stack_gemma270_modernb_openelm.py: 47 modules, 2431 lines
Relative error of output 0 in the simulator: 5.278e-03
Relative error of output 1 in the simulator: 6.068e-03
Relative error of output 2 in the simulator: 6.617e-03
1 passed
~~~

The fix was run again with one part left out at a time (lines of the changed kernel):
- src/gemma270/plan.py:27: needed; without it: E   KeyError: 'g1.work_aQ'
- src/gemma270/stretches.py:52: needed; without it: E   concourse.bass_interp.DeadlockException: Deadlock detected!
- src/schedule.py:18: needed; without it: E   concourse.bass_interp.DeadlockException: Deadlock detected!

## Why

The change put the gain_rows matmul (I-246) into g0.front, which also writes g.work_aQ (I-400), while schedule.py:18 ended gain_rows at load, so arena.py could lay both on the same bytes; check.log 13927 shows g.work_aQ_226 waiting. It also put Queries.turn into g1.behindB, where two norm_tiles calls already take two work_a tiles and KeysValues two work_b tiles, from tags with two slots each. With all edits the check passed; leaving out schedule.py:18 or stretches.py:52 alone brought a deadlock. The runs do not separate work_a from work_b, and no printed line ties work_b_1620 to g1.behindB. In these runs the build deadlocked where work moved into a section met that section's other tiles on shared bytes or in full scratch tags, and held where it stood outside or its tiles were kept apart.

Read before the verdict: src/schedule.py:1-80, src/gemma270/plan.py:1-80, src/common/arena.py:1-70, src/common/pipe.py:1-80, src/gemma270/front.py:8-87, src/gemma270/qkv.py:50-129, src/gemma270/stretches.py:38-102, src/gemma270/qkv.py:1-49.
